# Will this change to a Trainium2 kernel pass its check?

The kernel runs 3 model parts in a row (loftr, wavlm, wan) on the 8 cores of one Trainium2 chip. It is written with Tile and Bass and kept as a source tree under src/, which a build step joins into one file. The check builds it, runs it in the instruction-level simulator with the race detector on, and compares the outputs with a reference. The source before the change passes.

## The change

~~~diff
--- a/src/loftr/load.py
+++ b/src/loftr/load.py
@@ -5,7 +5,7 @@
 from src.loftr.config import D, N_ROWS, ROW_BIASES, TILES
 LOADS = [
     *(Load(f"loftr.w_{name}", own=128) for name in "kqv"), Load("loftr.w_o"), Load("loftr.w_mup:0"), Load("loftr.w_mup:1"),
-    Load("loftr.w_mdown:0"), Load("loftr.w_mdown:1", gate="loftr.mix + 1 us"),
+    Load("loftr.w_mdown:0", gate="loftr.mix + 1 us"), Load("loftr.w_mdown:1"),
 ]
 def tokens(k):
     k.live["loftr.x_all"] = [k.sbuf("loftr.x_all") for _ in range(TILES)]
--- a/src/loftr/plan.py
+++ b/src/loftr/plan.py
@@ -6,7 +6,7 @@
     Buf("loftr.w_o", (6, D), BF16, "start", "loftr.out"),
     Buf("loftr.w_mup:0", (3, HIDDEN), BF16, "start", "loftr.up"),
     Buf("loftr.w_mup:1", (3, HIDDEN), BF16, "start", "loftr.up"),
-    Buf("loftr.w_mdown:0", (6, D), BF16, "start", "loftr.down"),
+    Buf("loftr.w_mdown:0", (6, D), BF16, "loftr.out", "loftr.down"),
     Buf("loftr.w_mdown:1", (6, D), BF16, "loftr.out", "loftr.down"),
     Buf("loftr.rows", (D,), BF16, "start", "loftr.down"),
     Buf("loftr.causal", (128,), BF16, "start", "loftr.attn"),
--- a/src/schedule.py
+++ b/src/schedule.py
@@ -18,7 +18,7 @@
     "start": (
         loftr_load.tokens, tables(LOGS), batch("first", "scalar", ident, vectors_of("first"), loftr_load.small),
         load("loftr.w_k"), batch("own", "sync", vectors_of("own"), loftr_load.own), load("loftr.w_q", "loftr.w_v", "loftr.w_o"),
-        batch("rows", "sync", loftr_load.rows), load("loftr.w_mup:0", "loftr.w_mup:1", "loftr.w_mdown:0"),
+        batch("rows", "sync", loftr_load.rows), load("loftr.w_mup:0", "loftr.w_mup:1"),
         batch("later", "sync", vectors_of("later"), wavlm_load.small, wan_load.small),
         opened("loftr.mix"), fill(2.8),
     ),
@@ -27,7 +27,7 @@
         attention.attend, opened("loftr.y"),
     ),
     "loftr.out": (
-        mlp.out_projection, load("loftr.w_mdown:1", "wavlm.w_q", "wavlm.w_k", "wavlm.w_v"),
+        mlp.out_projection, load("loftr.w_mdown:0", "loftr.w_mdown:1", "wavlm.w_q", "wavlm.w_k", "wavlm.w_v"),
         batch("tables", "sync", other_tables, wavlm_load.positions), fill(1),
     ),
     "loftr.up": (tables(GELU), mlp.up),
~~~

## Review

The diff moves loftr.w_mdown:0 to a later load, gives it the gate "loftr.mix + 1 us" and drops that gate from loftr.w_mdown:1. The question is where gates, Load and w_mdown are read across src/.

~~~text
$ grep -rnE 'gate|w_mdown|Load\(|def load|mix \+' src
src/wan/mlp.py:30:    gate, x3, tmp = t["wan.gate5"], t["wan.x3"], k.sbuf("wan.last")
src/wan/mlp.py:33:        nc.vector.tensor_tensor(tmp[p, :], t["wan.b_down"][p, :], gate[p, at], ALU.mult)
src/wan/mlp.py:60:        pipe.touch("dve", t["wan.gate5"])
src/wan/mlp.py:67:            gate = t["wan.gate5"][:, lo : lo + 384]
src/wan/mlp.py:68:            pipe.job([128, 384], pairs, "dve", lambda e, ps, out=out, gate=gate: e.tensor_tensor(out, ps, gate, ALU.mult))
src/wan/plan.py:16:    *quarters("cq", D, *[("wan.qk", "wan.queries")] * 3, ("wan.gates", "wan.queries")),
src/wan/plan.py:17:    *quarters("co", D, *[("wan.gates", "wan.crossout")] * 4),
src/wan/plan.py:18:    *quarters("up", HIDDEN, *[("wan.gates", "wan.up")] * 4),
src/wan/plan.py:35:    Buf("wan.gate2", (HALF,), F32, "wan.gates", "wan.out"),
src/wan/plan.py:36:    Buf("wan.gate5", (D,), F32, "wan.gather", "wan.down"),
src/wan/plan.py:43:    Buf("wan.ck_all", (HEADS, MEMORY), BF16, "wan.gates", "wan.cross"),
src/wan/plan.py:44:    Buf("wan.cv_all", (HEADS // 2, 2, 256), BF16, "wan.gates", "wan.cross"),
src/wan/mod.py:40:def gate2(k):
src/wan/mod.py:42:    k.live["wan.gate2"] = gate = k.sbuf("wan.gate2")
src/wan/mod.py:51:        k.nc.vector.tensor_copy(gate[:, 384 * c : 384 * c + 384], ps[:].rearrange("p n c -> p (n c)"))
src/wan/mod.py:52:def gate5(k):
src/wan/mod.py:54:    k.live["wan.gate5"] = gate = k.sbuf("wan.gate5")
src/wan/mod.py:61:        copy(k.nc.scalar if c % 2 else k.nc.vector, gate[:, 384 * c : 384 * c + 384], ps[:].rearrange("p n c -> p (n c)"))
src/wan/load.py:5:    Load("wan.w_mod/a", share=(384, 0)), Load("wan.w_ck", own=256), Load("wan.w_cv", own=256, gate="wavlm.mix_all"), Load("wan.w_k", own=256),
src/wan/load.py:6:    Load("wan.w_q", own=256, gate="wavlm.h2 + 3 us"), Load("wan.w_mod:0/b", share=(768, 3072)), Load("wan.w_v", own=256),
src/wan/load.py:7:    Load("wan.w_mod:1/b", share=(768, 3072), gate="wavlm.parts + 3 us"), Load("wan.w_o|0"), Load("wan.w_o|1", gate="wan.x + 3 us"), Load("wan.w_o|2"),
src/wan/load.py:8:    Load("wan.w_o|3", gate="wan.stat_q_all"), *(Load(f"wan.w_cq|{q}") for q in (0, 2, 1)),
src/wan/load.py:9:    Load("wan.w_cq|3", gate="wan.mix_all"), *(Load(f"wan.w_co|{q}") for q in (0, 2, 1, 3)),
src/wan/load.py:10:    *(Load(f"wan.w_up|{q}") for q in (0, 2, 1, 3)), Load("wan.w_down", rows=HTILE),
src/wan/out.py:32:        nc.vector.tensor_tensor(x2[:, at], ps[:], t["wan.gate2"][:, at], ALU.mult)
src/wavlm/load.py:8:LOADS = [Load(f"wavlm.w_{name}", own=128) for name in "qkv"] + [Load("wavlm.w_o", gate="loftr.y"), Load("wavlm.w_up"), Load("wavlm.w_down")]
src/schedule.py:21:        batch("rows", "sync", loftr_load.rows), load("loftr.w_mup:0", "loftr.w_mup:1", "loftr.w_mdown:0"),
src/schedule.py:30:        mlp.out_projection, load("loftr.w_mdown:1", "wavlm.w_q", "wavlm.w_k", "wavlm.w_v"),
src/schedule.py:72:    "wan.gates": (
src/schedule.py:75:        opened("wan.h2"), fill(3), mod.gate2, step(mod.gain, 4),
src/schedule.py:84:        mod.gate5, wan_mlp.bias_rows, fill(3.5),
src/common/stages.py:4:    "wavlm.reduce", "wavlm.end", "wan.x", "wan.values", "wan.qk", "wan.v", "wan.rope", "wan.attn", "wan.gates",
src/common/stream.py:14:    gate: str = ""
src/common/stream.py:22:    def issue(self, gate=""):
src/common/stream.py:28:        if gate:
src/common/stream.py:29:            after(k.tc, section, k.exchange.sent[gate], "the exchange has the DMA engines to itself")
src/common/stream.py:56:        if load.gate:
src/common/stream.py:57:            after(k.tc, section, k.exchange.sent[load.gate], "the exchange has the DMA engines to itself")
src/common/steps.py:2:def load(*names):
src/common/steps.py:10:def batch(name, queue, *adders, gate=""):
(49 lines in all)
~~~

Gates are consumed at src/common/stream.py:57 through k.exchange.sent[load.gate]. What does the stream do with a load, on which queue, and which other state depends on load order?

~~~text
$ cat -n src/common/stream.py | sed -n '1,80p'
1	import re
2	from dataclasses import dataclass
3	from src.common.order import after
4	from src.common.own import own_heads, own_share
5	from src.common.types import PART
6	RING = 8
7	PIECE = 1536
8	@dataclass(frozen=True)
9	class Load:
10	    buf: str
11	    own: int = 0
12	    share: tuple = ()
13	    rows: int = PART
14	    gate: str = ""
15	class Batch:
16	    def __init__(self, k, queue, name):
17	        self.k, self.queue, self.name, self.items, self.tiles = k, queue, name, [], []
18	    def add(self, tile, out, src):
19	        self.items.append((out, src))
20	        if not any(tile is t for t in self.tiles):
21	            self.tiles.append(tile)
22	    def issue(self, gate=""):
23	        k = self.k
24	        sem = k.tc.alloc_semaphore("batch_" + self.name)
25	        with k.tc.tile_critical(name="batch_" + self.name, done={(sem, 16 * len(self.items)): self.tiles}) as section:
26	            for out, src in self.items:
27	                self.queue.dma_start(out=out, in_=src).then_inc(sem, 16)
28	        if gate:
29	            after(k.tc, section, k.exchange.sent[gate], "the exchange has the DMA engines to itself")
30	class Stream:
31	    def __init__(self, k, loads):
32	        self.k, self.loads, self.count = k, {load.buf: load for load in loads}, 0
33	        self.ring = [k.tc.alloc_semaphore(f"stream{i}") for i in range(RING)]
34	    def issue(self, *names):
35	        for name in names:
36	            self._issue(self.loads.pop(name))
37	    def _issue(self, load):
38	        k = self.k
39	        sem, self.count = self.ring[self.count % RING], self.count + 1
40	        k.live[load.buf] = tile = k.sbuf(load.buf)
41	        name, kind, part = re.fullmatch(r"([^/:|]+)([:|]?)(\d?)(?:/.*)?", load.buf).groups()
42	        src = k.ins[name.replace(".", "_")].rearrange("(k p) n -> p k n", p=load.rows)
43	        if load.share:
44	            src = src[:, :, own_share(k.pid, *load.share)]
45	        if load.own:
46	            src = src[:, :, own_heads(k.pid, load.own)]
47	        if kind:
48	            n = src.shape[1] // {":": 2, "|": 4}[kind]
49	            src = src[:, n * int(part) : n * (int(part) + 1), :]
50	        n = -(-src.shape[2] // PIECE)
51	        width = src.shape[2] // n
52	        with k.tc.tile_critical(name="load_" + re.sub(r"\W", "_", load.buf), done={(sem, 16 * n): [tile]}) as section:
53	            for lo in range(0, n * width, width):
54	                at = slice(lo, lo + width)
55	                k.nc.sync.dma_start(out=tile[0 : load.rows, :, at], in_=src[:, :, at]).then_inc(sem, 16)
56	        if load.gate:
57	            after(k.tc, section, k.exchange.sent[load.gate], "the exchange has the DMA engines to itself")
~~~

The earlier result places the gate lookup in k.exchange.sent; who fills sent, which keys exist, and where are sent entries with a microsecond suffix made?

~~~text
$ grep -rnE 'sent\b|loftr\.mix|opened\(| us"|def after|def fill' src
src/wan/mod.py:28:    after(k.tc, k.exchange.sent["wan.mod/b"], k.exchange.sent["wan.stats arrived"], "the statistics have the DMA engines to themselves")
src/wan/fold.py:15:            k.mark("wan.x + 3 us", one)
src/wan/memory.py:40:            k.mark("wavlm.parts + 3 us", value)
src/wan/memory.py:57:        after(k.tc, load, k.exchange.sent["wan.mix_all"], "the exchange has the DMA engines to itself")
src/wan/load.py:6:    Load("wan.w_q", own=256, gate="wavlm.h2 + 3 us"), Load("wan.w_mod:0/b", share=(768, 3072)), Load("wan.w_v", own=256),
src/wan/load.py:7:    Load("wan.w_mod:1/b", share=(768, 3072), gate="wavlm.parts + 3 us"), Load("wan.w_o|0"), Load("wan.w_o|1", gate="wan.x + 3 us"), Load("wan.w_o|2"),
src/wavlm/out.py:27:    k.mark("wavlm.h2 + 3 us", halves.two_parts(k, parts[0][:], parts[1][:], x1[:]))
src/schedule.py:23:        opened("loftr.mix"), fill(2.8),
src/schedule.py:27:        attention.attend, opened("loftr.y"),
src/schedule.py:41:        opened("wavlm.h2"), wavlm_load.gains, fill(1),
src/schedule.py:49:    "wavlm.mlp": (wavlm_mlp.mlp, close, opened("wan.x"), tables(LOGS)),
src/schedule.py:75:        opened("wan.h2"), fill(3), mod.gate2, step(mod.gain, 4),
src/schedule.py:83:        opened("wan.parts"), mlp.send_output, enter.send_output, tables(GELU),
src/common/warm.py:10:    def fill(self, ns):
src/common/stream.py:29:            after(k.tc, section, k.exchange.sent[gate], "the exchange has the DMA engines to itself")
src/common/stream.py:57:            after(k.tc, section, k.exchange.sent[load.gate], "the exchange has the DMA engines to itself")
src/common/order.py:7:def after(tc, later, earlier, reason):
src/common/steps.py:4:def opened(name, stream=None):
src/common/steps.py:6:def fill(us):
src/common/exchange.py:7:        self.sent = {}
src/common/exchange.py:25:        self.sent[self.open_name] = self.sent[name] = self.cc.last_trigger
src/common/kernel.py:33:        self.exchange.sent[name] = instruction
src/loftr/mlp.py:14:    w, mix, rows, x = t["loftr.w_o"], t["loftr.mix_in"], t["loftr.rows"], t["loftr.x"]
src/loftr/mlp.py:19:    k.mark("loftr.mix + 1 us", started)
src/loftr/plan.py:25:    Buf("loftr.mix", (8, TOKENS), BF16, "loftr.attn", "loftr.up"),
src/loftr/plan.py:26:    Buf("loftr.mix_in", (8, TOKENS), BF16, "start", "loftr.out"),
src/loftr/plan.py:36:EXCHANGES = {"loftr.mix": ("loftr.mix_in",), "loftr.y": ("wavlm.hT", "wavlm.mix_all")}
src/loftr/attention.py:12:        self.rows, self.s, self.mix = k.sbuf("loftr.k_rows"), k.sbuf("loftr.s"), k.sbuf("loftr.mix")
src/loftr/load.py:8:    Load("loftr.w_mdown:0"), Load("loftr.w_mdown:1", gate="loftr.mix + 1 us"),
~~~

Stream lines 6-57 show loads issued on nc.sync, ring of 8 semaphores by issue count, and an after for a gate; the mark "loftr.mix + 1 us" is at src/loftr/mlp.py:19. Which instruction does that mark name, and what precedes it?

~~~text
$ cat -n src/loftr/mlp.py | sed -n '1,75p'
1	from src.common.exchange import SLOTS, TILE_MAJOR_ROWS, by_token, store
2	from src.common.halves import two_parts
3	from src.common.linear import accumulate, row_bias
4	from src.common.norm import inverse_root, normalize
5	from src.common.pipe import copy
6	from src.common.transpose import columns_with_gain, rows_to_columns
7	from src.common.types import ACT, ALU, BF16
8	from src.loftr.config import EPS, N_ROWS, ROW_BIASES, TILES, TOKENS
9	CHUNKS = (slice(0, 384), slice(384, 768))
10	def row_index(name):
11	    return ROW_BIASES.index(name)
12	def out_projection(k):
13	    nc, t = k.nc, k.live
14	    w, mix, rows, x = t["loftr.w_o"], t["loftr.mix_in"], t["loftr.rows"], t["loftr.x"]
15	    t["loftr.x2_ps"] = banks = [k.psum([TOKENS, 384]) for _ in CHUNKS]
16	    for ps, at in zip(banks, CHUNKS):
17	        pick, row = row_bias(k, rows, N_ROWS, row_index("b_o"), at.start, at.stop, TOKENS)
18	        started = accumulate(nc, ps[:], [(pick, row), (k.consts.ident[0:TOKENS, 0:TOKENS], x[:, at])], stop=False)
19	    k.mark("loftr.mix + 1 us", started)
20	    start_up(k)
21	    raw = k.small("ln80_raw", [TOKENS, 2, nc.vector.BN_STATS_DIM])
22	    for n, (ps, at) in enumerate(zip(banks, CHUNKS)):
23	        accumulate(nc, ps[:], [(mix[:, i, :], w[:, i, at]) for i in range(6)], start=False)
24	        nc.vector.bn_stats(raw[:, n, :], ps[:])
25	    mv, rstd = k.small("ln80_mv", [TOKENS, nc.vector.BN_AGGR_DIM]), k.small("ln80_rstd", [TOKENS, 1])
26	    nc.vector.bn_aggr(mv[:], raw[:])
27	    inverse_root(k, rstd[:], mv[:, 1:2], EPS)
28	    t["loftr.x2n"] = x2n = k.sbuf("loftr.x2n")
29	    for ps, at in zip(banks, CHUNKS):
30	        normalize(k, x2n[:, at], ps[:], mv[:, 0:1], rstd[:])
31	def start_up(k):
32	    k.live["loftr.up_ps"] = banks = [k.psum([128, 6, TOKENS]) for _ in range(2)]
33	    for half, ps in enumerate(banks):
34	        column_bias(k, ps, row_index("b_mup") + half, 0)
35	def column_bias(k, ps, row, first):
36	    pick = k.consts.ident[0:N_ROWS, row : row + 1].to_broadcast([N_ROWS, TOKENS])
37	    for n in range(ps.shape[1]):
38	        at = slice((first + n) * 128, (first + n + 1) * 128)
39	        k.nc.tensor.matmul(ps[:, n, :], k.live["loftr.rows"][0:N_ROWS, at], pick, start=n == 0, stop=False, skip_group_check=True)
40	def residual_parts(k):
41	    t = k.live
42	    t["loftr.x2_parts"] = high, low = k.sbuf("loftr.x2_high"), k.sbuf("loftr.x2_low")
43	    for ps, at in zip(t.pop("loftr.x2_ps"), CHUNKS):
44	        two_parts(k, high[:, at], low[:, at], ps[:])
45	def up(k):
46	    nc, t = k.nc, k.live
47	    h2T, t["loftr.hid"] = k.sbuf("loftr.h2T"), k.sbuf("loftr.hid")
48	    gain, bias = k.vectors["loftr_g_m"], k.vectors["loftr_b_m"]
49	    rows_to_columns(k, t["loftr.x2n"], TOKENS, 6, columns_with_gain(k, h2T, gain, bias), per=4)
50	    residual_parts(k)
51	    w = [t[f"loftr.w_mup:{i}"] for i in range(2)]
52	    for half, ps in enumerate(t.pop("loftr.up_ps")):
53	        for n in range(6):
54	            m = 6 * half + n
55	            for i in range(6):
56	                nc.tensor.matmul(ps[:, n, :], w[i // 3][:, i % 3, m * 128 : (m + 1) * 128], h2T[:, i, :], start=False, stop=i == 5, skip_group_check=True)
57	        nc.scalar.activation(t["loftr.hid"][:, 6 * half : 6 * half + 6, :], ps[:], ACT.Gelu_apprx_tanh)
58	        if half == 0:
59	            start_down(k)
60	def start_down(k):
61	    t = k.live
62	    t["loftr.y_ps"] = banks = [k.psum([128, 3, TOKENS]) for _ in range(2)]
63	    for c, ps in enumerate(banks):
64	        column_bias(k, ps, row_index("b_mdown"), 3 * c)
65	        for x2 in t["loftr.x2_parts"]:
66	            for f in range(3):
67	                at = slice((3 * c + f) * 128, (3 * c + f + 1) * 128)
68	                k.nc.tensor.matmul(ps[:, f, :], x2[:, at], k.consts.ident[0:TOKENS, 0:TOKENS], start=False, stop=False, skip_group_check=True)
69	def down(k):
70	    nc, t = k.nc, k.live
71	    yT, hid = k.sbuf("loftr.yT"), t["loftr.hid"]
72	    for half in range(2):
73	        w = t[f"loftr.w_mdown:{half}"]
74	        for f in range(6):
75	            for i in range(6):
~~~

Line 19 is k.mark("loftr.mix + 1 us", started), and started comes from the accumulate call of line 18. Next, from stream.py:57: what does exchange.sent hold, and when do the exchanges wait?

~~~text
$ cat -n src/common/exchange.py | sed -n '1,50p'
1	from src.common.types import BF16, CORES
2	GROUP = [list(range(CORES))]
3	class Exchange:
4	    def __init__(self, k, buffers, shared):
5	        self.k, self.buffers, self.shared = k, buffers, shared
6	        self.arrived = {}
7	        self.sent = {}
8	        self.open_name = None
9	    def open(self, name, stream=None):
10	        k = self.k
11	        for b in self.buffers[name]:
12	            k.live[b] = self._in_hbm(b) if b in self.shared else k.sbuf(b)
13	        outs = [self._all(b) for b in self.buffers[name]]
14	        self.open_name, self.block = name, k.tc.collective(replica_groups=GROUP, shared_outs=outs, sems=len(outs), stream=stream)
15	        self.cc = self.block.__enter__()
16	        self.incs = {b: (sem, 0) for b, sem in zip(self.buffers[name], self.cc.sems)}
17	    def _in_hbm(self, name):
18	        return self.k.nc.dram_tensor(name.replace(".", "_"), list(self.shared[name]), BF16, addr_space="Shared")
19	    def _all(self, name):
20	        return self.k.live[name][:, :] if name in self.shared else self.k.live[name][:]
21	    def send(self, buf, form, src, dst=None, **more):
22	        name = self.buffers[self.open_name][buf] if isinstance(buf, int) else buf
23	        dst, (sem, inc) = self.k.live[name][:] if dst is None else dst, self.incs[name]
24	        self.incs[name] = sem, inc + self.cc.remote_dma_broadcast_einops(dst, src, remote_sem=sem, **form, **more)
25	        self.sent[self.open_name] = self.sent[name] = self.cc.last_trigger
26	    def wait(self, *names):
27	        for name in names:
28	            wait = self.cc.wait_inc(*self.incs.pop(name), acquire=[self._all(name)])
29	            self.arrived.setdefault(self.open_name, wait)
30	            self.arrived[name] = wait
31	    def close(self):
32	        self.wait(*self.incs)
33	        self.block.__exit__(None, None, None)
34	        self.open_name = None
35	SLOTS = dict(repeat="R p c -> S p R c")
36	ROWS = dict(repeat="R (j t) c -> S (R j) t c")
37	TILE_MAJOR_ROWS = dict(repeat="R (t j) c -> S (R j) t c")
38	SWAP_COLUMNS = dict(rearrange="R p S c -> S p R c")
39	SWAP_ROWS = dict(rearrange="R (S j) c -> S (R j) c")
40	SWAP_TILE_ROWS = dict(rearrange="R (S j) t c -> S (R j) t c")
41	def gather(k, name, src):
42	    k.exchange.send(name + "_hbm", SLOTS, src, k.live[name + "_hbm"][:, :].rearrange("p (r c) -> p r c", r=CORES))
43	def fetch(k, name):
44	    k.live[name] = tile = k.sbuf(name)
45	    k.nc.sync.dma_start(out=tile[:].rearrange("p r c -> p (r c)"), in_=k.live[name + "_hbm"][:, :])
46	def by_token(rows, tiles):
47	    return rows[:, :].rearrange("(t m) c -> m t c", t=tiles)
48	def store(k, queue, out, rows):
49	    n = out.shape[1] // 2
50	    with k.tc.If(k.pids[queue] == 0):
~~~

The diff moves the start stage of loftr.w_mdown:0 in src/loftr/plan.py. Which buffers are placed beside it, with what sizes and lifetimes, and is placement automatic or by listed offset?

~~~text
$ cat -n src/loftr/plan.py | sed -n '1,40p'
1	from src.common.arena import Buf
2	from src.common.types import BF16, F32, PART
3	from src.loftr.config import D, HIDDEN, TILES, TOKENS
4	BUFS = [
5	    *(Buf(f"loftr.w_{name}", (6, 128), BF16, "start", "loftr.attn") for name in "qkv"),
6	    Buf("loftr.w_o", (6, D), BF16, "start", "loftr.out"),
7	    Buf("loftr.w_mup:0", (3, HIDDEN), BF16, "start", "loftr.up"),
8	    Buf("loftr.w_mup:1", (3, HIDDEN), BF16, "start", "loftr.up"),
9	    Buf("loftr.w_mdown:0", (6, D), BF16, "start", "loftr.down"),
10	    Buf("loftr.w_mdown:1", (6, D), BF16, "loftr.out", "loftr.down"),
11	    Buf("loftr.rows", (D,), BF16, "start", "loftr.down"),
12	    Buf("loftr.causal", (128,), BF16, "start", "loftr.attn"),
13	    Buf("loftr.x_all", (D,), BF16, "start", "loftr.attn", bufs=TILES),
14	    Buf("loftr.x", (D,), BF16, "start", "loftr.out", rows=TOKENS),
15	    Buf("loftr.junk", (D,), BF16, "loftr.qkv", "loftr.qkv"),
16	    Buf("loftr.hT", (6, TILES * PART), BF16, "loftr.qkv", "loftr.attn"),
17	    Buf("loftr.e", (256,), F32, "loftr.qkv", "loftr.attn", bufs=4),
18	    Buf("loftr.qT", (TILES * PART,), BF16, "loftr.qkv", "loftr.attn"),
19	    Buf("loftr.kT", (TILES * PART,), BF16, "loftr.qkv", "loftr.attn"),
20	    Buf("loftr.v", (TILES, 2, 65), BF16, "start", "loftr.attn"),
21	    Buf("loftr.k_rows", (4, 128), BF16, "loftr.qkv", "loftr.attn"),
22	    Buf("loftr.s", (2, TILES, 128), BF16, "loftr.qkv", "loftr.attn"),
23	    Buf("loftr.state", (2, 65), BF16, "loftr.qkv", "loftr.attn", bufs=2),
24	    Buf("loftr.root", (256,), F32, "loftr.qkv", "loftr.attn", bufs=2),
25	    Buf("loftr.mix", (8, TOKENS), BF16, "loftr.attn", "loftr.up"),
26	    Buf("loftr.mix_in", (8, TOKENS), BF16, "start", "loftr.out"),
27	    Buf("loftr.x2_high", (D,), BF16, "loftr.up", "loftr.up", rows=TOKENS),
28	    Buf("loftr.x2_low", (D,), BF16, "loftr.up", "loftr.up", rows=TOKENS),
29	    Buf("loftr.x2n", (D,), BF16, "loftr.out", "loftr.up", rows=TOKENS),
30	    Buf("loftr.h2T", (6, TOKENS), BF16, "loftr.up", "loftr.up"),
31	    Buf("loftr.hid", (12, TOKENS), BF16, "loftr.up", "loftr.down"),
32	    Buf("loftr.y", (D,), BF16, "loftr.down", "wan.up", rows=TOKENS),
33	    Buf("loftr.yT", (6, 64), BF16, "loftr.down", "wavlm.attn"),
34	    Buf("loftr.yT_all", (6, TOKENS), BF16, "loftr.down", "loftr.down"),
35	]
36	EXCHANGES = {"loftr.mix": ("loftr.mix_in",), "loftr.y": ("wavlm.hT", "wavlm.mix_all")}
37	SHARED = {"loftr.y_all": (TILES * PART, D)}
~~~

The start-of-stage names of line 9 go to src/common/arena.py's Buf; exchange.py shows sent holds the last trigger of a send; mlp.py:19 enters the suffixed name with what accumulate returns at line 18. How does the arena place buffers?

~~~text
$ grep -rnE . src/common/arena.py
1:import re
2:from dataclasses import dataclass
3:from src.common.stages import at
4:from src.common.types import F32, PART
5:SBUF_BYTES = 209_000
6:BANK = 2048
7:@dataclass(frozen=True)
8:class Buf:
9:    name: str
10:    shape: tuple
11:    dtype: object
12:    first: str
13:    last: str
14:    bufs: int = 1
15:    rows: int = PART
16:    @property
17:    def bytes(self):
18:        n = 4 if self.dtype == F32 else 2
19:        for d in self.shape:
20:            n *= d
21:        return -(-n // 32) * 32
22:    def meets(self, other):
23:        return at(self.first) <= at(other.last) and at(other.first) <= at(self.last)
24:def place(bufs):
25:    placed = []
26:    for b in sorted(bufs, key=lambda b: (-b.bytes * b.bufs, b.name)):
27:        size, low = b.bytes * b.bufs, 0
28:        for start, end, _ in sorted((s, e, o.name) for s, e, o in placed if b.meets(o)):
29:            if start - low >= size:
30:                break
31:            low = max(low, end)
32:        placed.append((low, low + size, b))
33:    top = max(e for _, e, _ in placed)
34:    assert top <= SBUF_BYTES, f"the plan needs {top} bytes of a partition"
35:    return {b.name: s for s, _, b in placed}, top
36:class Live(dict):
37:    def __init__(self, bufs):
38:        super().__init__()
39:        self.bufs, self.stage = bufs, "start"
40:    def __getitem__(self, name):
(61 lines in all)
~~~

stream.py:57 calls after from src/common/order.py: does it add a wait or a scheduling-order constraint?

~~~text
$ cat -n src/common/order.py | sed -n '1,40p'
1	import concourse.bass as bass
2	from concourse import mybir
3	SP = mybir.EngineType.SP
4	WAIT = mybir.DependencyInfo(mybir.DependencyClass.Sync, mybir.DependencyReason.DATA)
5	def _ins(x):
6	    return x.ins if isinstance(x, bass.BassInstruction) else x
7	def after(tc, later, earlier, reason):
8	    tc.add_manual_dep(_ins(later), _ins(earlier).name, WAIT, reason=reason)
~~~

order.py shows what after does, and src/common/kernel.py:33 fills sent from a mark. How does mark pick its instruction, and what is k.sbuf mapped to?

~~~text
$ cat -n src/common/kernel.py | sed -n '1,75p'
1	from src.common.arena import Arena
2	from src.common.consts import Consts
3	from src.common.exchange import Exchange
4	from src.common.pipe import Pipe
5	from src.common.stream import Batch, Stream
6	from src.common.types import F32
7	from src.common.vectors import Vectors
8	from src.common.warm import Warm
9	class Pids(dict):
10	    def __missing__(self, queue):
11	        self[queue] = queue.partition_id()
12	        return self[queue]
13	class Kernel:
14	    def __init__(self, tc, ins, outs, pool, psum, scratch, bufs, loads, exchanges, shared):
15	        self.tc, self.nc, self.ins, self.outs = tc, tc.nc, ins, outs
16	        self.arena = Arena(tc, pool, psum, bufs)
17	        self.scratch = scratch
18	        self.sbuf, self.psum = self.arena.sbuf, self.arena.psum
19	        self.live = self.arena.live
20	        self.pids = Pids()
21	        self.exchange = Exchange(self, exchanges, shared)
22	        self.stream = Stream(self, loads)
23	        self.vectors = Vectors(self)
24	        self.consts = Consts(self)
25	        self.warm = Warm(self)
26	        self._pipe_sets = []
27	    @property
28	    def pid(self):
29	        return self.pids[self.nc.sync]
30	    def small(self, name, shape, dtype=F32):
31	        return self.scratch.tile(shape, dtype, name=name, tag=name)
32	    def mark(self, name, instruction):
33	        self.exchange.sent[name] = instruction
34	        return instruction
35	    def pipe_semaphores(self):
36	        if not self._pipe_sets:
37	            self._pipe_sets = [[self.tc.alloc_semaphore(f"pipe{i}_{e}") for e in ("pe", "dve", "act")] for i in range(Pipe.SETS)]
38	        self._pipe_sets.append(self._pipe_sets.pop(0))
39	        return self._pipe_sets[-1]
40	    def batch(self, queue, name):
41	        return Batch(self, queue, name)
~~~

Arena lines 26-31 place by size and then name, with first fit against stage overlap; mark records its instruction and returns it, and after adds a Sync dependency. Which buffers outside the loftr plan live in loftr stages, beside the moved loftr.w_mdown:0 of plan.py line 9?

~~~text
$ grep -rnE '(Buf|quarters)\(f?"[^l].*"(start|loftr\.[a-z]+)"|^TILES|^TOKENS|^D,|^D =|^HIDDEN|^MEMORY|^HALF|TILES.*= ' src
src/wan/config.py:2:D, HALF = 1536, 768
src/wan/config.py:3:TILES = 12
src/wan/config.py:5:TOKENS = 64
src/wan/config.py:6:MEMORY = 256
src/wan/config.py:7:HIDDEN, HTILE, HTILES = 560, 112, 5
src/wan/plan.py:22:    Buf("wan.rows", (D,), BF16, "start", "wan.reduce"),
src/wan/plan.py:53:    Buf("wan.b_v", (256,), BF16, "start", "wan.values"),
src/wavlm/config.py:2:D, HALF = 768, 384
src/wavlm/config.py:4:TOKENS = 64
src/wavlm/config.py:5:HIDDEN = 384
src/wavlm/plan.py:5:    Buf("wavlm.w_q", (6, 128), BF16, "start", "wavlm.qkv"),
src/wavlm/plan.py:6:    Buf("wavlm.w_k", (6, 128), BF16, "start", "wavlm.qkv"),
src/wavlm/plan.py:7:    Buf("wavlm.w_v", (6, 128), BF16, "start", "wavlm.qkv"),
src/wavlm/plan.py:8:    Buf("wavlm.w_o", (6, D), BF16, "loftr.qkv", "wavlm.out"),
src/wavlm/plan.py:11:    Buf("wavlm.rows", (D,), BF16, "start", "wavlm.reduce"),
src/wavlm/plan.py:12:    Buf("wavlm.gain_rows", (D,), BF16, "start", "wavlm.attn", rows=4),
src/wavlm/plan.py:14:    Buf("wavlm.pos", (2, 2, 256), BF16, "start", "wavlm.attn"),
src/wavlm/plan.py:15:    Buf("wavlm.hT", (8, 6 * TOKENS), BF16, "loftr.qkv", "wavlm.qkv"),
src/wavlm/plan.py:18:    Buf("wavlm.kp", (2, 512), BF16, "start", "wavlm.attn"),
src/wavlm/plan.py:23:    Buf("wavlm.mix_all", (8, TOKENS), BF16, "loftr.attn", "wavlm.out"),
src/common/warm.py:3:BUFS = [Buf("warm", (512,), BF16, "start", "wan.end")]
src/common/consts.py:9:    Buf("consts", (sum(COLUMNS.values()),), BF16, "start", "wan.end"),
src/common/consts.py:10:    Buf("ident", (128,), BF16, "start", "wan.end"),
src/common/consts.py:11:    Buf("ones", (128,), BF16, "start", "wan.end"),
src/common/consts.py:12:    Buf("const_values", (8,), F32, "start", "wan.end"),
src/common/consts.py:13:    Buf("ones32", (128,), F32, "start", "wan.attn"),
src/common/consts.py:14:    Buf("pair_mean", (128,), F32, "start", "wan.crossout"),
src/common/vectors.py:10:    Buf("vec.rows_first", (128,), BF16, "start", "loftr.qkv"),
src/common/vectors.py:11:    Buf("vec.rows_own", (128,), BF16, "start", "loftr.qkv"),
src/common/vectors.py:12:    Buf("vec.rows_later", (128,), BF16, "start", "loftr.down"),
src/common/vectors.py:13:    Buf("vec.cols_first", (SIZES["first"],), F32, "start", "loftr.up"),
src/common/vectors.py:14:    Buf("vec.cols_own", (SIZES["own"],), F32, "start", "loftr.up"),
src/common/vectors.py:15:    Buf("vec.cols_later", (SIZES["later"],), F32, "start", "wan.end"),
src/loftr/config.py:2:D = 768
src/loftr/config.py:4:TILES = 5
src/loftr/config.py:5:TOKENS = 80
src/loftr/config.py:6:HIDDEN = 1536
~~~

Still unread after arena.py line 40: does k.sbuf build a new tile at the offset with a dependency on the former tenants?

~~~text
$ cat -n src/common/arena.py | sed -n '36,61p'
36	class Live(dict):
37	    def __init__(self, bufs):
38	        super().__init__()
39	        self.bufs, self.stage = bufs, "start"
40	    def __getitem__(self, name):
41	        b = self.bufs.get(name)
42	        assert b is None or at(b.first) <= at(self.stage) <= at(b.last), f"{name} in {self.stage}: planned for {b.first} ... {b.last}"
43	        return super().__getitem__(name)
44	class Arena:
45	    def __init__(self, tc, pool, psum, bufs):
46	        self.tc, self.pool, self.banks = tc, pool, psum
47	        self.bufs = {b.name: b for b in bufs}
48	        assert len(self.bufs) == len(bufs), "two buffers of one name"
49	        self.offsets, self.top = place(bufs)
50	        self.live = Live(self.bufs)
51	    def sbuf(self, name, rows=None):
52	        b = self.bufs[name]
53	        assert at(b.first) <= at(self.live.stage) <= at(b.last), f"{name} taken in {self.live.stage}: planned for {b.first} ... {b.last}"
54	        shape = [rows or b.rows, *b.shape]
55	        return self.pool.tile(shape, b.dtype, name=re.sub(r"\W", "_", name), tag=name, bufs=b.bufs, offset=self.offsets[name])
56	    def psum(self, shape, dtype=F32, kind="one"):
57	        return self.banks.tile(shape, dtype, name="ps_" + kind, tag=kind, **KINDS[kind])
58	KINDS = {
59	    "one": dict(offset=0, bufs=7), "five": dict(offset=0, bufs=5), "sums": dict(offset=5 * BANK, bufs=2),
60	    "warm": dict(offset=7 * BANK, bufs=1),
61	}
~~~

The plan grep gave the loftr-stage tenants outside loftr, and arena.py:55 takes a pool tile at a fixed offset with no hand-made wait; how Tile guards the reuse was not shown. From the schedule hunks: what stands before both loads in issue order?

~~~text
$ cat -n src/schedule.py | sed -n '12,50p'
12	LOADS = [*loftr_load.LOADS, *wavlm_load.LOADS, *wan_load.LOADS]
13	EXCHANGES = {**loftr_plan.EXCHANGES, **wavlm_plan.EXCHANGES, **wan_plan.EXCHANGES}
14	SHARED = {**loftr_plan.SHARED, **wavlm_plan.SHARED, **wan_plan.SHARED}
15	ORDERED = {getattr(mybir.EngineType, e) for e in ("SP", "PE", "DVE", "Activation", "Pool")}
16	LOGS, EXPS, GELU = "natural_log_exp_and_others", "exp_and_others", "gelu_apprx_tanh_and_others"
17	WORK = {
18	    "start": (
19	        loftr_load.tokens, tables(LOGS), batch("first", "scalar", ident, vectors_of("first"), loftr_load.small),
20	        load("loftr.w_k"), batch("own", "sync", vectors_of("own"), loftr_load.own), load("loftr.w_q", "loftr.w_v", "loftr.w_o"),
21	        batch("rows", "sync", loftr_load.rows), load("loftr.w_mup:0", "loftr.w_mup:1", "loftr.w_mdown:0"),
22	        batch("later", "sync", vectors_of("later"), wavlm_load.small, wan_load.small),
23	        opened("loftr.mix"), fill(2.8),
24	    ),
25	    "loftr.qkv": (attention.heads,),
26	    "loftr.attn": (
27	        attention.attend, opened("loftr.y"),
28	    ),
29	    "loftr.out": (
30	        mlp.out_projection, load("loftr.w_mdown:1", "wavlm.w_q", "wavlm.w_k", "wavlm.w_v"),
31	        batch("tables", "sync", other_tables, wavlm_load.positions), fill(1),
32	    ),
33	    "loftr.up": (tables(GELU), mlp.up),
34	    "loftr.down": (mlp.down, tables(LOGS), mlp.rows, turn_vectors, fill(2)),
35	    "wavlm.qkv": (
36	        load("wavlm.w_o", "wavlm.w_up", "wavlm.w_down", "wan.w_mod/a", "wan.w_ck"),
37	        batch("memory", "sync", wan_load.memory, wan_load.angles), wavlm_qkv.qkv,
38	    ),
39	    "wavlm.attn": (
40	        wavlm_attention.attend, load("wan.w_cv", "wan.w_k"),
41	        opened("wavlm.h2"), wavlm_load.gains, fill(1),
42	    ),
43	    "wavlm.out": (wavlm_out.out_projection,),
44	    "wavlm.gather": (
45	        wavlm_out.gather_rows, arrived("wavlm.h2T"),
46	        tables(EXPS), mod.silu, memory.columns, wavlm_out.residual_rows, load("wan.w_q", "wan.w_mod:0/b", "wan.w_v"), step(mod.modulation, "a"),
47	        step(mod.send, "a"), memory.keys, make_pairs, tables(GELU), fill(1.5),
48	    ),
49	    "wavlm.mlp": (wavlm_mlp.mlp, close, opened("wan.x"), tables(LOGS)),
50	    "wan.mod": (memory.values, load("wan.w_mod:1/b", "wan.w_o|0"), rope.tables, fill(1.4)),
~~~

The schedule with the diff's hunk applied has both mdown loads after mlp.out_projection, and the listing has SP in the set ORDERED; the exchange close within attend was not shown. Three hazards are to be weighed: reuse of attention memory, a cycle through the gate, and ring counts. How Tile guards reuse at fixed offsets was not read and stays open. Does the changed kernel pass the check?

## Verdict

1. The change moves the load of loftr.w_mdown:0 and its planned first stage from start to loftr.out, and moves the gate from w_mdown:1 to w_mdown:0.
2. Gate and cycle: mlp.py:19 marks what accumulate returns at line 18, before the w_o products of line 23. schedule.py:30 issues the loads after out_projection, so the key exists. No wait of the marked instruction on a later SP load was seen. ORDERED names SP, so w_mdown:1 likely follows the gated load; its own gate is likely redundant.
3. Ring: stream.py:39 counts loads. The order is w_k, w_q, w_v, w_o, mup:0, mup:1, mdown:0, mdown:1 before and after, so each load keeps its semaphore.
4. Memory: arena.py:24-32 sorts by bytes and then name. The moved buffer no longer meets loftr.hT and loftr.x_all, which end in loftr.attn, so it may now share bytes with them. Arena line 42 asserts the stages at each lookup. If it does, the load needs a wait on their earlier readers; arena.py:55 leaves that to the pool, whose code was not read, so this hazard is open and weighs most. The gate on a PE matmul alone may not cover readers on other engines.
5. Capacity: the lifetime only shrinks, though first fit can move others; overflow is unlikely.
6. The weight is looked up at mlp.py:73, after the load, whose done map lists the tile at stream.py:52. The likely outcome is a pass.

Forecast: passes.

## The check

~~~text
tile_stack_loftr_wavlm_wan.py: 47 modules, 2104 lines
Relative error of output 0 in the simulator: 3.004e-03
Relative error of output 1 in the simulator: 8.288e-03
Relative error of output 2 in the simulator: 7.934e-03
1 passed
~~~

## What the pass rests on

The check passed, with relative errors 3.004e-03, 8.288e-03 and 7.934e-03, which does not show why. The late load's data must reach the readers in down. What does the library say of done in tile_critical?

~~~text
$ grep -rnE 'def tile_critical|done=|done:|done\b.*sem|no_sync|def add_manual_dep|overlap.*(offset|tile)|DependencyClass' lib/concourse/tile.py
(library or docs, not printed)
~~~

Those lines of lib/concourse/tile.py name three NoSync dependencies, at 1700, 1823 and 2256, and did not define tile_critical or its done argument. Which library file defines tile_critical and explains done?

~~~text
$ grep -rnE 'tile_critical|\bdone\b' lib/concourse
(library or docs, not printed)
~~~

The list pointed to lib/concourse/tile_rust.pyi, lines 849 to 854, where tile_critical takes done as a map from semaphore and count to a list of APs. What does its description say of the wait?

~~~text
$ cat -n lib/concourse/tile_rust.pyi | sed -n '845,915p'
(library or docs, not printed)
~~~

Lines 849 to 855 of the stub give the done argument as a type, a map from semaphore and count to a list, without a description. The wait on loftr.w_mdown:0's arrival carries the late load. Does its tile's place in the done map at stream.py:52 decide the outcome?

The load of loftr.w_mdown:0 now starts after the projection's first matmuls, and the rest of out_projection and up stand between it and the reads in down. The done map at src/common/stream.py:52 binds 16 * n increments of the ring semaphore to the tile, and so likely makes the PE matmuls of down wait for the DMA. With the tile left out of the map for this one buffer, the PE engine likely has no wait on the arrival, and its reads race with the DMA writes.

~~~diff
--- a/src/common/stream.py
+++ b/src/common/stream.py
@@ -49,7 +49,7 @@
             src = src[:, n * int(part) : n * (int(part) + 1), :]
         n = -(-src.shape[2] // PIECE)
         width = src.shape[2] // n
-        with k.tc.tile_critical(name="load_" + re.sub(r"\W", "_", load.buf), done={(sem, 16 * n): [tile]}) as section:
+        with k.tc.tile_critical(name="load_" + re.sub(r"\W", "_", load.buf), done={(sem, 16 * n): [] if load.buf == "loftr.w_mdown:0" else [tile]}) as section:
             for lo in range(0, n * width, width):
                 at = slice(lo, lo + width)
                 k.nc.sync.dma_start(out=tile[0 : load.rows, :, at], in_=src[:, :, at]).then_inc(sem, 16)
~~~

The run likely stops with a data race on loftr_w_mdown_0 between the sync queue's DMA write and a PE matmul read in down. A refusal of the empty list at the build is the lesser possibility.

~~~text
tile_stack_loftr_wavlm_wan.py: 47 modules, 2104 lines
Relative error of output 0 in the simulator: 3.004e-03
Relative error of output 1 in the simulator: 8.288e-03
Relative error of output 2 in the simulator: 7.934e-03
1 passed
~~~

The kernel passed with the same three errors when the tile was left out of the map, so the forecast race did not appear and an empty list does not remove the guard. What do the docs say of done?

~~~text
$ grep -rnE 'done=|without `?done|`done`' docs
(library or docs, not printed)
~~~

The grep pointed to docs/trainium-docs/programming-models/02-tile.md, lines 118 to 160: the section's drains stay, and a warning is given, when its body writes a tensor that is not in the done map. That likely has a part in the pass. What do lines 118 to 163 say of a tile listed under too low a count?

~~~text
$ cat -n docs/trainium-docs/programming-models/02-tile.md | sed -n '118,163p'
(library or docs, not printed)
~~~

By lines 118 to 163, a later access to a tensor that the body writes and the done map does not list waits for all earlier work, which likely covers the first attempt's pass. For a listed tile, Tile makes dependent code after the section wait for the value of the tile's key, or of all its keys if it has several. Does binding loftr.w_mdown:0 to value 1, with the whole 16 * n listed beside it, lose the arrival wait?

The value 16 * n in the done map of src/common/stream.py:52 tells Tile when the late load of loftr.w_mdown:0 is complete, and later readers of the tile wait for it. Leaving the tile out fell back on another wait. If the tile is listed at value 1, and the full value is kept with no tile so that the body is still covered, the matmuls of down wait for one of the 16 increments, so the reads likely start with the DMA write unfinished and unordered.

~~~diff
--- a/src/common/stream.py
+++ b/src/common/stream.py
@@ -49,7 +49,7 @@
             src = src[:, n * int(part) : n * (int(part) + 1), :]
         n = -(-src.shape[2] // PIECE)
         width = src.shape[2] // n
-        with k.tc.tile_critical(name="load_" + re.sub(r"\W", "_", load.buf), done={(sem, 16 * n): [tile]}) as section:
+        with k.tc.tile_critical(name="load_" + re.sub(r"\W", "_", load.buf), done={(sem, 1): [tile], (sem, 16 * n): []} if load.buf == "loftr.w_mdown:0" else {(sem, 16 * n): [tile]}) as section:
             for lo in range(0, n * width, width):
                 at = slice(lo, lo + width)
                 k.nc.sync.dma_start(out=tile[0 : load.rows, :, at], in_=src[:, :, at]).then_inc(sem, 16)
~~~

The check likely fails in the run with the race detector naming a race, a semaphore race or a data race, on loftr_w_mdown_0 between the sync queue's DMA write and the PE matmul read in down.

~~~text
tile_stack_loftr_wavlm_wan.py: 47 modules, 2104 lines
E   concourse.bass_interp.WorkerRaceCondition: Worker process crashed during simulation: 1 (exit code 1), 2 (exit code 1), 3 (exit code 1), 4 (exit code 1), 5 (exit code 1), 6 (exit code 1), 7 (exit code 1), 8 (exit code 1)
E   Worker 1 raised bass_rust.SemaphoreRace: PE (I-4256) waits for semaphore $107 stream6 >= 1, which can be met part-way through SP (I-642) (incremented it to 16): on hardware the wait may pass before all of it has landed.
E   (The other workers' errors are in this exception's `raised`, and on stderr.)
1 failed
~~~

## Why

The changed kernel passed. In src/common/stream.py, line 52 lists each loaded tile under its ring semaphore at 16 * n. With loftr.w_mdown:0 listed at 1, and 16 * n kept with no tile, the run stopped with SemaphoreRace: a PE instruction waits for stream6 >= 1, which SP (I-642) can meet part-way to 16. This bears out the arrival value; the runs do not isolate the gate, the load order or the reuse of attention memory.

The first try slipped in taking an empty list to remove the wait. By 02-tile.md, an access to a tensor that done= leaves out and the section's body writes waits for all earlier work; that kernel passed.

In these runs the load of loftr.w_mdown:0 held with its tile listed at 16 * n, and failed with it listed at 1.

Read before the verdict: src/common/stream.py:1-80, src/loftr/mlp.py:1-75, src/common/exchange.py:1-50, src/loftr/plan.py:1-40, src/common/order.py:1-40, src/common/kernel.py:1-75, src/common/arena.py:36-61, src/schedule.py:12-50.
